# Will this change to a Trainium2 kernel pass its check?

The kernel runs 3 model parts in a row (internvit, dcn, santa) on the 8 cores of one Trainium2 chip. It is written with Tile and Bass and kept as a source tree under src/, which a build step joins into one file. The check builds it, runs it in the instruction-level simulator with the race detector on, and compares the outputs with a reference. The source before the change passes.

## The change

~~~diff
--- a/src/internvit/front.py
+++ b/src/internvit/front.py
@@ -56,12 +56,12 @@
         6: [lambda: vectors(env, units.plain)],
         17: [lambda: env.exchange.scatter(sb["iv_mixr0"][:], sb["iv_mixT"][:, 0])],
         19: [lambda: proj.residual(env, 0, units.plain)],
-        21: [lambda: fold.gain(env)],
-        22: [lambda: proj.residual(env, 1, units.plain)],
-        23: folds,
-        25: [first.project, lambda: env.stream.enter("iv_attend0", depth=8, behind="proj0")],
-        28: [first.center],
-        30: [first.send],
+        22: [first.project, lambda: env.stream.enter("iv_attend0", depth=8, behind="proj0")],
+        23: [lambda: fold.gain(env)],
+        24: [first.center],
+        26: [first.send],
+        28: [lambda: proj.residual(env, 1, units.plain)],
+        29: folds,
     }
     for k in range(TICKS):
         units.tick(k)
--- a/src/internvit/plan.py
+++ b/src/internvit/plan.py
@@ -51,6 +51,6 @@
     out += halves("iv_part", [128, 8, 8, 64], BF16, down, ("dcn_first", "sa_norm"))
     out += halves("iv_recv", [128, 8, 512], BF16, ("iv_proj1", "dcn_deep2"), finish)
     out += halves("iv_yT", [128, 8, 64], BF16, finish, ("sa_norm", "sa_norm"))
-    out += halves("iv_rows", [64, 1024], BF16, ("sa_norm", "sa_norm"), ("sa_finish", "sa_finish"))
+    out += halves("iv_rows", [64, 1024], BF16, ("dcn_deep2", "sa_norm"), ("sa_finish", "sa_finish"))
     return out
 
--- a/src/schedule.py
+++ b/src/schedule.py
@@ -35,7 +35,7 @@
         weights = iv_weights.weights(ins) + dcn_weights.weights(ins) + sa_weights.weights(ins)
         bufs = consts.buffers(STAGES[0], STAGES[-1]) + vectors.buffers(STAGES[0], STAGES[-1])
         bufs += iv_plan.buffers() + dcn_plan.buffers() + sa_plan.buffers()
-        bufs += [landing.buffer("sa_norm", "sa_finish") for landing in LANDING.values()]
+        bufs += [landing.buffer("dcn_deep2" if n == "y0_0" else "sa_norm", "sa_finish") for n, landing in LANDING.items()]
         bufs += [b for w in weights for b in w.buffers()]
         env = Env(tc, ins, outs, Arena(pool, STAGES, bufs), Banks(psum))
         env.stream.add(iv_weights.first_loads(ins), weights)
@@ -51,12 +51,13 @@
         with env.exchange.open([sb[n][:] for n in ("dcn_xT", "dcn_hid1r", "dcn_x1r")], 3, "third"):
             second_perceptron(env)
             dcn_columns(env)
-        with env.exchange.open([sb["sa_hall"][:], sb["iv_recv1"][:]], 2, "fourth"):
+        with env.exchange.open([sb["sa_hall"][:], sb["iv_recv1"][:], sb["y0_0"][:]], 3, "fourth"):
             send_part(env, 1)
+            send_rows(env, "y0_0", "iv_rows0", [finish.turn_rows(env, 0, env.banks.ring(7))])
             columns, deep = dcn_tokens(env)
             sa_norm.apply(env, env.banks.ring(6, 7))
             env.exchange.gather(sb["sa_hall"][:], sb["sa_h"][:], "R p c t -> S p R c t")
-        with env.exchange.open([sb["sa_recv"][:]] + [sb[n][:] for n in LANDING], 5, "fifth"):
+        with env.exchange.open([sb[n][:] for n in ("sa_recv", "y0_1", "y1", "y2")], 4, "fifth"):
             santa(env, rows_of_y0_and_y1(env, columns, deep))
 def setup(env):
     env.tables.use(LN_EXP)
@@ -76,13 +77,13 @@
 def first_perceptron(env):
     ring, small = (0, 1, 2, 3, 4, 5), env.banks.ring(6, 7)
     second = front.Project(env, 1, small)
+    mlp.up(env, 0, ring, (0, 1))
     second.project()
-    mlp.up(env, 0, ring, (0,))
     env.stream.enter("iv_attend0", "iv_proj0", "iv_proj1", "iv_up0", depth=4, behind="proj1")
+    mlp.up(env, 0, ring, (2,))
     second.center()
-    mlp.up(env, 0, ring, (1,))
+    mlp.up(env, 0, ring, (3,))
     second.send()
-    mlp.up(env, 0, ring, (2, 3))
     mlp.down(env, 0, ring)
     send_part(env, 0)
 def second_perceptron(env):
@@ -112,17 +113,14 @@
     dcn_rest.join(env, columns, deep, sa_config.MINE)
     return columns, deep
 def rows_of_y0_and_y1(env, columns, deep):
-    turned = [finish.turn_rows(env, 0, env.banks.ring(6))]
     finish.total(env, 1, env.banks.ring(7))
     for others in sa_config.OTHERS:
         dcn_rest.join(env, columns, deep, others)
-    turned.append(finish.turn_rows(env, 1, env.banks.ring(7)))
-    return turned + dcn_output.turn_rows(env, env.banks.ring(3, 4))
-def send_rows(env, turned):
-    for name, rows, banks in (("y0_0", "iv_rows0", turned[:1]), ("y0_1", "iv_rows1", turned[1:2]), ("y1", "dcn_rows", turned[2:])):
-        for g, ps in enumerate(banks):
-            env.nc.scalar.copy(env.sb[rows][:, g * 1024 : (g + 1) * 1024], ps[:].rearrange("p c d -> p (c d)"))
-        send(env, name, rows)
+    return [finish.turn_rows(env, 1, env.banks.ring(7))] + dcn_output.turn_rows(env, env.banks.ring(3, 4))
+def send_rows(env, name, rows, turned):
+    for g, ps in enumerate(turned):
+        env.nc.scalar.copy(env.sb[rows][:, g * 1024 : (g + 1) * 1024], ps[:].rearrange("p c d -> p (c d)"))
+    send(env, name, rows)
 def send(env, name, rows):
     slots = [LANDING[name].slot(env.sb, rank) for rank in range(CORES)]
     env.exchange.send_to_zero(slots, env.sb[name][:], env.sb[rows][:])
@@ -132,14 +130,14 @@
     warm.keep(env, 5, 10, sb["sa_wup_0"][:, 0, 0:512])
     sa_mlp.up(env, ring, range(1))
     env.stream.enter("sa_norm", "sa_up", "sa_down", depth=4)
-    send_rows(env, turned)
+    send_rows(env, "y0_1", "iv_rows1", turned[:1])
+    send_rows(env, "y1", "dcn_rows", turned[1:])
     sa_mlp.up(env, ring, range(1, 8))
     sa_mlp.down(env, (0, 1, 2, 3, 4, 5))
     env.exchange.scatter(sb["sa_recv"][:], sb["sa_part"][:].rearrange("p s n t -> p s (n t)"))
-    store(env, [(LANDING["y0_0"], env.outs[0], CUTS[0]), (LANDING["y0_1"], env.outs[0], CUTS[1])])
+    store(env, [(LANDING["y0_0"], env.outs[0], CUTS[0]), (LANDING["y0_1"], env.outs[0], CUTS[1]), (LANDING["y1"], env.outs[1], CUTS[0])])
     warm.keep(env, 6, 14, sb["sa_wdown_0"][:, 0, 0:512])
     sa_finish.total(env, env.banks.ring(7))
-    store(env, [(LANDING["y1"], env.outs[1], CUTS[0])], "sa_total")
     sa_finish.rows(env, small)
     send(env, "y2", "sa_rows")
     store(env, [(LANDING["y2"], env.outs[2], [(0, 24, 0)])])
~~~

## Review

The diff moves the send of y0_0 from the fifth exchange to the fourth and starts iv_rows0 and the y0_0 landing at dcn_deep2. This look reads src/schedule.py, the file with most hunks: which stages exist, in which order do the engines get the moved work, and where do the exchange counts stand?

~~~text
$ cat -n src/schedule.py | sed -n '1,80p'
1	from contextlib import ExitStack
2	from src.common import consts, vectors, warm
3	from src.common.arena import Arena
4	from src.common.banks import Banks
5	from src.common.env import Env
6	from src.common.kinds import ENG, PSUM
7	from src.common.tables import LN_EXP
8	from src.common.outputs import Landing, store
9	from src.common.rank import CORES
10	from src.common.tokens import CUTS
11	from src.dcn import config as dcn_config
12	from src.dcn import first as dcn_first
13	from src.dcn import output as dcn_output
14	from src.dcn import plan as dcn_plan
15	from src.dcn import rest as dcn_rest
16	from src.dcn import weights as dcn_weights
17	from src.internvit import config as iv_config
18	from src.internvit import finish, front, mlp, qkv
19	from src.internvit import plan as iv_plan
20	from src.internvit import weights as iv_weights
21	from src.santa import config as sa_config
22	from src.santa import finish as sa_finish
23	from src.santa import mlp as sa_mlp
24	from src.santa import norm as sa_norm
25	from src.santa import plan as sa_plan
26	from src.santa import weights as sa_weights
27	STAGES = ["load", "iv_norm", "iv_attend0", "iv_proj0", "iv_proj1", "iv_up0", "iv_down0"]
28	STAGES += ["iv_up1", "iv_finish0", "iv_down1", "dcn_first", "dcn_deep2", "dcn_cross1", "dcn_deep3", "dcn_join"]
29	STAGES += ["sa_norm", "sa_up", "sa_down", "sa_finish"]
30	LANDING = {n: Landing(n, rows, width) for n, rows, width in (("y0_0", 64, 1024), ("y0_1", 64, 1024), ("y1", 64, 2048), ("y2", 24, 2048))}
31	def run(tc, ins, outs):
32	    with ExitStack() as stack:
33	        pool = stack.enter_context(tc.tile_pool(name="arena", bufs=1))
34	        psum = stack.enter_context(tc.tile_pool(name="banks", bufs=1, space=PSUM))
35	        weights = iv_weights.weights(ins) + dcn_weights.weights(ins) + sa_weights.weights(ins)
36	        bufs = consts.buffers(STAGES[0], STAGES[-1]) + vectors.buffers(STAGES[0], STAGES[-1])
37	        bufs += iv_plan.buffers() + dcn_plan.buffers() + sa_plan.buffers()
38	        bufs += [landing.buffer("sa_norm", "sa_finish") for landing in LANDING.values()]
39	        bufs += [b for w in weights for b in w.buffers()]
40	        env = Env(tc, ins, outs, Arena(pool, STAGES, bufs), Banks(psum))
41	        env.stream.add(iv_weights.first_loads(ins), weights)
42	        sb = env.sb
43	        stack.enter_context(tc.manual_schedule(engines={ENG.PE, ENG.Activation, ENG.DVE, ENG.Pool}))
44	        setup(env)
45	        with env.exchange.open([sb["iv_mixr0"][:], sb["iv_mixr1"][:], sb["iv_h2all0"][:]], 3, "first"):
46	            units = front.keys_and_values(env)
47	            folds = [lambda: dcn_first.fold(env, "dcn_wd1"), lambda: dcn_first.fold(env, "dcn_wc0"), lambda: dcn_first.bias_plus_one(env)]
48	            front.attention(env, units, folds)
49	        with env.exchange.open([sb["iv_h2all1"][:], sb["iv_recv0"][:]], 2, "second"):
50	            first_perceptron(env)
51	        with env.exchange.open([sb[n][:] for n in ("dcn_xT", "dcn_hid1r", "dcn_x1r")], 3, "third"):
52	            second_perceptron(env)
53	            dcn_columns(env)
54	        with env.exchange.open([sb["sa_hall"][:], sb["iv_recv1"][:]], 2, "fourth"):
55	            send_part(env, 1)
56	            columns, deep = dcn_tokens(env)
57	            sa_norm.apply(env, env.banks.ring(6, 7))
58	            env.exchange.gather(sb["sa_hall"][:], sb["sa_h"][:], "R p c t -> S p R c t")
59	        with env.exchange.open([sb["sa_recv"][:]] + [sb[n][:] for n in LANDING], 5, "fifth"):
60	            santa(env, rows_of_y0_and_y1(env, columns, deep))
61	def setup(env):
62	    env.tables.use(LN_EXP)
63	    env.stream.enter("load", depth=8)
64	    iv_weights.early_columns(env)
65	    qkv.prepare(env)
66	    for page, prefix, names in (
67	        (0, "internvit", iv_config.VECTORS),
68	        (0, "dcn", dcn_config.VECTORS),
69	        (1, "dcn", dcn_config.MORE_VECTORS),
70	        (1, "santa", sa_config.VECTORS),
71	    ):
72	        for v in names:
73	            env.vectors.load(page, f"{prefix}_{v}", env.ins[f"{prefix}_{v}"][:], env.nc.gpsimd)
74	    iv_weights.own_rows(env)
75	    env.stream.enter("iv_norm", depth=8)
76	def first_perceptron(env):
77	    ring, small = (0, 1, 2, 3, 4, 5), env.banks.ring(6, 7)
78	    second = front.Project(env, 1, small)
79	    second.project()
80	    mlp.up(env, 0, ring, (0,))
~~~

Lines 27-29 put dcn_deep2 four stages before sa_norm, and lines 54-60 show y0_0 landing in the fifth exchange before the change. The engine order of the moved work is not yet shown in full. This look reads on in src/schedule.py: what stands before and after the moved turn_rows, send_rows and store, and which banks and stream stages surround them?

~~~text
$ cat -n src/schedule.py | sed -n '76,155p'
76	def first_perceptron(env):
77	    ring, small = (0, 1, 2, 3, 4, 5), env.banks.ring(6, 7)
78	    second = front.Project(env, 1, small)
79	    second.project()
80	    mlp.up(env, 0, ring, (0,))
81	    env.stream.enter("iv_attend0", "iv_proj0", "iv_proj1", "iv_up0", depth=4, behind="proj1")
82	    second.center()
83	    mlp.up(env, 0, ring, (1,))
84	    second.send()
85	    mlp.up(env, 0, ring, (2, 3))
86	    mlp.down(env, 0, ring)
87	    send_part(env, 0)
88	def second_perceptron(env):
89	    ring, small = (0, 1, 2, 3, 4, 5), env.banks.ring(6, 7)
90	    mlp.up(env, 1, ring)
91	    finish.total(env, 0, small)
92	    env.exchange.gather(env.sb["dcn_xT"][:], env.sb["iv_yT0"][:], "R p c t -> S p R c t")
93	    mlp.down(env, 1, ring)
94	def send_part(env, half):
95	    env.exchange.scatter(env.sb[f"iv_recv{half}"][:], env.sb[f"iv_part{half}"][:].rearrange("p s n t -> p s (n t)"))
96	def dcn_columns(env):
97	    ring = env.banks.ring(0, 1, 2, 3, 4, 5)
98	    sb = env.sb
99	    dcn_first.own_columns(env)
100	    dcn_first.deep(env, ring)
101	    env.exchange.scatter(sb["dcn_hid1r"][:], sb["dcn_hid1"][:])
102	    dcn_first.cross(env, ring)
103	    env.exchange.scatter(sb["dcn_x1r"][:], sb["dcn_x1"][:])
104	def dcn_tokens(env):
105	    ring, small = env.banks.ring(0, 1, 2, 3, 4, 5), env.banks.ring(6, 7)
106	    dcn_rest.deep2(env, ring)
107	    env.stream.enter("iv_down0", "iv_up1", "iv_finish0", "iv_down1", "dcn_first", "dcn_deep2", depth=8, behind="dcn_wd2")
108	    columns = dcn_rest.cross1(env, ring, small)
109	    env.stream.enter("dcn_cross1", depth=8, behind="dcn_wc1")
110	    deep = dcn_rest.deep3(env, ring)
111	    env.stream.enter("dcn_deep3", "dcn_join", depth=8, behind="dcn_wd3")
112	    dcn_rest.join(env, columns, deep, sa_config.MINE)
113	    return columns, deep
114	def rows_of_y0_and_y1(env, columns, deep):
115	    turned = [finish.turn_rows(env, 0, env.banks.ring(6))]
116	    finish.total(env, 1, env.banks.ring(7))
117	    for others in sa_config.OTHERS:
118	        dcn_rest.join(env, columns, deep, others)
119	    turned.append(finish.turn_rows(env, 1, env.banks.ring(7)))
120	    return turned + dcn_output.turn_rows(env, env.banks.ring(3, 4))
121	def send_rows(env, turned):
122	    for name, rows, banks in (("y0_0", "iv_rows0", turned[:1]), ("y0_1", "iv_rows1", turned[1:2]), ("y1", "dcn_rows", turned[2:])):
123	        for g, ps in enumerate(banks):
124	            env.nc.scalar.copy(env.sb[rows][:, g * 1024 : (g + 1) * 1024], ps[:].rearrange("p c d -> p (c d)"))
125	        send(env, name, rows)
126	def send(env, name, rows):
127	    slots = [LANDING[name].slot(env.sb, rank) for rank in range(CORES)]
128	    env.exchange.send_to_zero(slots, env.sb[name][:], env.sb[rows][:])
129	def santa(env, turned):
130	    ring, small = (0, 1, 2, 5), env.banks.ring(6, 7)
131	    sb = env.sb
132	    warm.keep(env, 5, 10, sb["sa_wup_0"][:, 0, 0:512])
133	    sa_mlp.up(env, ring, range(1))
134	    env.stream.enter("sa_norm", "sa_up", "sa_down", depth=4)
135	    send_rows(env, turned)
136	    sa_mlp.up(env, ring, range(1, 8))
137	    sa_mlp.down(env, (0, 1, 2, 3, 4, 5))
138	    env.exchange.scatter(sb["sa_recv"][:], sb["sa_part"][:].rearrange("p s n t -> p s (n t)"))
139	    store(env, [(LANDING["y0_0"], env.outs[0], CUTS[0]), (LANDING["y0_1"], env.outs[0], CUTS[1])])
140	    warm.keep(env, 6, 14, sb["sa_wdown_0"][:, 0, 0:512])
141	    sa_finish.total(env, env.banks.ring(7))
142	    store(env, [(LANDING["y1"], env.outs[1], CUTS[0])], "sa_total")
143	    sa_finish.rows(env, small)
144	    send(env, "y2", "sa_rows")
145	    store(env, [(LANDING["y2"], env.outs[2], [(0, 24, 0)])])
~~~

Lines 80-85 show up group 1 of half 0 running after the stream.enter of line 81; the change puts groups 0 and 1 before it. Hazards so far: up group 1 weights not loaded yet, arena bytes of iv_rows0 and y0_0 shared from dcn_deep2 on, exchange counts, and bank 7 reuse. This look opens src/internvit/weights.py, imported at line 20: which stage loads the up weights, and which names gate them?

~~~text
$ cat -n src/internvit/weights.py | sed -n '1,60p'
1	from src.common.kinds import ds, repeat
2	from src.common.stream import Weight
3	from src.common.tokens import CUTS
4	def first_loads(ins):
5	    x = [(f"iv_x{t}", ins["internvit_x"][t * 128 : (t + 1) * 128, :]) for t in range(8)]
6	    w = [(f"iv_w{n}", ins[f"internvit_w_{n}"][:, :].rearrange("(p c) n -> p c n", c=8)) for n in "kqv"]
7	    return x[:4] + w + x[4:]
8	def weights(ins):
9	    return [
10	        Weight("iv_wo", ins["internvit_w_o"], "iv_proj0", "iv_proj1"),
11	        Weight("iv_wup", ins["internvit_w_up"], "iv_up0", "iv_up1", per=2),
12	        Weight("iv_wdown", ins["internvit_w_down"], "iv_down0", "iv_down1"),
13	    ]
14	def early_columns(env):
15	    nc, ins, raw = env.nc, env.ins, env.sb["iv_early_raw"]
16	    for i, n in enumerate(("g_a", "b_a")):
17	        nc.scalar.dma_start(out=raw[:, 8 * i : 8 * i + 8], in_=ins[f"internvit_{n}"][:].rearrange("(p c) -> p c", c=8))
18	    for i, n in enumerate(("b_k", "b_q")):
19	        nc.scalar.dma_start(out=raw[:, 16 + i : 17 + i], in_=ins[f"internvit_{n}"][:].unsqueeze(1))
20	    nc.scalar.dma_start(out=env.sb["iv_bv"][:], in_=repeat(ins["internvit_b_v"][:], 0, 128))
21	    nc.vector.tensor_copy(env.sb["iv_early"][:], raw[:])
22	def own_rows(env):
23	    me = env.rank.on(env.nc.gpsimd)
24	    x = env.ins["internvit_x"]
25	    for b in (0, 1):
26	        for first, n, row in CUTS[b]:
27	            env.nc.gpsimd.dma_start(out=env.sb["iv_own"][first : first + n, b, :], in_=x[ds(me * n + row, n), :])
~~~

Lines 8-13 give iv_wup the stage names iv_up0 and iv_up1, with per=2, and iv_wo the names iv_proj0 and iv_proj1; they do not show what triggers the loads, which src.common.stream (imported at line 2) likely decides. The lookup covers src/common for enter, behind, depth and start placement: where is a weight load issued, and how does the arena place a buffer against another's last stage?

~~~text
$ grep -rnE 'behind|depth|def |class |bounds|dependency|add_dep|release|\.tile\(' src/common
src/common/tokens.py:3:def pick(full, half, first, n, row):
src/common/transpose.py:1:def turn(env, out, in_):
src/common/warm.py:1:def keep(env, bank, times, moving):
src/common/outputs.py:5:class Landing:
src/common/outputs.py:6:    def __init__(self, name, rows, width):
src/common/outputs.py:11:    def buffer(self, first, last):
src/common/outputs.py:13:    def slot(self, sb, rank):
src/common/outputs.py:16:    def store(self, env, out, cuts, behind):
src/common/outputs.py:22:                if behind:
src/common/outputs.py:23:                    env.order.hold(dma.ins, behind)
src/common/outputs.py:24:def store(env, jobs, behind=None):
src/common/outputs.py:27:            landing.store(env, out, cuts, behind)
src/common/arena.py:7:class Buf:
src/common/arena.py:8:    def __init__(self, name, shape, dtype, first, last, need=None, early=None):
src/common/arena.py:11:    def bytes(self):
src/common/arena.py:16:class Plan:
src/common/arena.py:17:    def __init__(self, bufs, stages, seed):
src/common/arena.py:31:    def put(self, b, born):
src/common/arena.py:46:def best_plan(bufs, stages, tries=200):
src/common/arena.py:50:class Arena:
src/common/arena.py:51:    def __init__(self, pool, stages, bufs):
src/common/arena.py:57:    def __getitem__(self, name):
src/common/arena.py:60:            self.tiles[name] = self.pool.tile(b.shape, b.dtype, name=name, tag=name, offset=self.plan.offset[name])
src/common/banks.py:3:class Banks:
src/common/banks.py:4:    def __init__(self, pool):
src/common/banks.py:7:    def take(self, bank, shape, dtype=F32):
src/common/banks.py:13:        return self.pool.tile(list(shape), dtype, name=f"{tag}_{self.count}", tag=tag, offset=bank * BANK_BYTES)
src/common/banks.py:14:    def ring(self, *ids):
src/common/banks.py:16:class Ring:
src/common/banks.py:17:    def __init__(self, banks, ids):
src/common/banks.py:19:    def next(self, shape, dtype=F32):
src/common/stream.py:5:class Weight:
src/common/stream.py:6:    def __init__(self, name, w, need, last, per=1, early="load"):
src/common/stream.py:10:    def buffers(self):
src/common/stream.py:13:    def loads(self):
src/common/stream.py:17:class Stream:
src/common/stream.py:18:    def __init__(self, env):
src/common/stream.py:23:    def add(self, first, weights):
src/common/stream.py:26:    def chunk(self, name, c):
src/common/stream.py:29:    def enter(self, *stages, depth=1, behind=None):
(112 lines in all)
~~~

The list points to src/common/stream.py lines 5-29 for enter and Weight, and src/common/arena.py for placement and lazy tile creation at line 60; it does not show what issues a load. This look reads stream.py: on which queue do the loads go, what does enter with depth and behind issue, and may mlp.up group 1 meet an unloaded iv_wup chunk?

~~~text
$ cat -n src/common/stream.py | sed -n '1,60p'
1	from collections import Counter
2	from src.common.arena import Buf
3	from src.common.kinds import BF16
4	RING = 8
5	class Weight:
6	    def __init__(self, name, w, need, last, per=1, early="load"):
7	        self.name, self.w, self.per = name, w, per
8	        self.k, self.n = w.shape
9	        self.early, self.need, self.last = early, need, last
10	    def buffers(self):
11	        shape = [128, self.per, self.n]
12	        return [Buf(f"{self.name}_{i}", shape, BF16, None, self.last, self.need, self.early) for i in range(self.k // 128 // self.per)]
13	    def loads(self):
14	        rows = 128 * self.per
15	        for i in range(self.k // rows):
16	            yield f"{self.name}_{i}", self.w[i * rows : (i + 1) * rows, :].rearrange("(c p) n -> p c n", p=128)
17	class Stream:
18	    def __init__(self, env):
19	        self.env = env
20	        self.sems = [env.tc.alloc_semaphore(f"stream{i}") for i in range(RING)]
21	        self.turn = 0
22	        self.waiting, self.per = [], {}
23	    def add(self, first, weights):
24	        self.per = {w.name: w.per for w in weights}
25	        self.waiting = first + [load for w in weights for load in w.loads()]
26	    def chunk(self, name, c):
27	        per = self.per[name]
28	        return self.env.sb[f"{name}_{c // per}"][:, c % per, :]
29	    def enter(self, *stages, depth=1, behind=None):
30	        born = self.env.sb.plan.born
31	        now = [(self.env.sb[name][:], src) for name, src in self.waiting if born[name] in stages]
32	        self.waiting = [(name, src) for name, src in self.waiting if born[name] not in stages]
33	        if now:
34	            self.issue(now, depth, behind, f"stream_{stages[-1]}")
35	    def issue(self, loads, depth, behind, name):
36	        nc, counts, flying, done = self.env.nc, Counter(), [], {}
37	        with self.env.tc.tile_critical(name=name, done=done) as section:
38	            if behind:
39	                self.env.order.hold(section, behind)
40	            for out, src in loads:
41	                if len(flying) >= depth:
42	                    nc.sync.wait_ge(*flying[-depth])
43	                sem = self.sems[self.turn % RING]
44	                self.turn += 1
45	                counts[sem.num] += 16
46	                nc.sync.dma_start(out=out, in_=src).then_inc(sem, 16)
47	                flying.append((sem, counts[sem.num]))
48	                done[flying[-1]] = [out]
~~~

The same list points to src/common/arena.py lines 7-60, where Buf takes first, last, need and early, and the Plan chooses offsets. This look reads that file: how are weights with an early stage placed, when are two buffers allowed the same bytes, and what turns an overlap of offsets into a wait between the old and the new tile?

~~~text
$ cat -n src/common/arena.py | sed -n '1,70p'
1	import random
2	from src.common.kinds import size_of
3	ALIGN = 64
4	SMALL = 2048
5	PROLOGUE = 2
6	LIMIT = 207 * 1024
7	class Buf:
8	    def __init__(self, name, shape, dtype, first, last, need=None, early=None):
9	        self.name, self.shape, self.dtype, self.first, self.last = name, list(shape), dtype, first, last
10	        self.need, self.early = need, early
11	    def bytes(self):
12	        n = size_of(self.dtype)
13	        for d in self.shape[1:]:
14	            n *= d
15	        return -(-n // ALIGN) * ALIGN
16	class Plan:
17	    def __init__(self, bufs, stages, seed):
18	        self.at = {s: i for i, s in enumerate(stages)}
19	        self.stages = stages
20	        self.placed, self.offset, self.born = [], {}, {}
21	        fixed = [b for b in bufs if b.first is not None]
22	        random.Random(seed).shuffle(fixed)
23	        fixed.sort(key=lambda b: (self.at[b.last] < PROLOGUE, -b.bytes()))
24	        fits = all(self.put(b, self.at[b.first]) for b in fixed)
25	        born, self.lateness = 0, 0 if fits else float("inf")
26	        for b in bufs if fits else ():
27	            if b.first is None:
28	                tries = range(max(born, self.at[b.early]), self.at[b.need] + 1)
29	                born = next((s for s in tries if self.put(b, s)), len(stages))
30	                self.lateness += born * b.bytes() if born < len(stages) else float("inf")
31	    def put(self, b, born):
32	        last, n = self.at[b.last], b.bytes()
33	        assert born <= last, b.name
34	        busy = sorted((o, o + m) for o, m, lo, hi in self.placed if lo <= last and born <= hi)
35	        gaps, end = [], 0
36	        for o, e in busy + [(LIMIT, LIMIT)]:
37	            if o - end >= n:
38	                gaps.append((end, o))
39	            end = max(end, e)
40	        if not gaps:
41	            return False
42	        spot = gaps[-1][1] - n if n < SMALL and b.first is not None else gaps[0][0]
43	        self.placed.append((spot, n, born, last))
44	        self.offset[b.name], self.born[b.name] = spot, self.stages[born]
45	        return True
46	def best_plan(bufs, stages, tries=200):
47	    plan = min((Plan(bufs, stages, seed) for seed in range(tries)), key=lambda p: p.lateness)
48	    assert plan.lateness < float("inf"), "arena: no plan fits"
49	    return plan
50	class Arena:
51	    def __init__(self, pool, stages, bufs):
52	        self.pool = pool
53	        self.bufs = {b.name: b for b in bufs}
54	        assert len(self.bufs) == len(bufs), "two buffers of one name"
55	        self.plan = best_plan(bufs, stages)
56	        self.tiles = {}
57	    def __getitem__(self, name):
58	        if name not in self.tiles:
59	            b = self.bufs[name]
60	            self.tiles[name] = self.pool.tile(b.shape, b.dtype, name=name, tag=name, offset=self.plan.offset[name])
61	        return self.tiles[name]
~~~

stream.py lines 29-34 issue just the loads whose planned birth stage is among the named ones, and arena.py lines 34-42 give bytes by stage overlap, so earlier iv_rows0 and y0_0 may shift births and offsets. How the tiles wait was not shown. The diff hunk on src/internvit/plan.py leads here: which tiles live across dcn_deep2, and until when do they hold bytes?

~~~text
$ cat -n src/internvit/plan.py | sed -n '1,56p'
1	from src.common.arena import Buf
2	from src.common.kinds import BF16, F32
3	def halves(name, shape, dtype, first, last):
4	    return [Buf(f"{name}{b}", shape, dtype, first[b], last[b]) for b in (0, 1)]
5	def buffers():
6	    out = [
7	        Buf("iv_h", [128, 4, 1024], BF16, "iv_norm", "iv_norm"),
8	        Buf("iv_stats", [128, 8, 2, 6], F32, "iv_norm", "iv_norm"),
9	        Buf("iv_mv", [128, 8, 2], F32, "iv_norm", "iv_norm"),
10	        Buf("iv_rstd", [128, 8, 2], F32, "iv_norm", "iv_norm"),
11	        Buf("iv_hT", [128, 8, 1024], BF16, "iv_norm", "iv_norm"),
12	        Buf("iv_wq", [128, 8, 128], BF16, "load", "iv_norm"),
13	        Buf("iv_wk", [128, 8, 128], BF16, "load", "iv_norm"),
14	        Buf("iv_wv", [128, 8, 128], BF16, "load", "iv_norm"),
15	        Buf("iv_bv", [128, 128], BF16, "load", "iv_norm"),
16	        Buf("iv_early_raw", [128, 18], BF16, "load", "iv_norm"),
17	        Buf("iv_early", [128, 18], F32, "load", "iv_norm"),
18	        Buf("iv_v", [128, 8, 256], BF16, "load", "iv_proj0"),
19	        Buf("iv_mixT", [128, 2, 8, 64], BF16, "iv_attend0", "iv_down0"),
20	        Buf("iv_own", [64, 2, 1024], BF16, "load", "iv_proj0"),
21	        Buf("iv_lsb_a", [128, 8], F32, "load", "iv_proj1"),
22	        Buf("iv_lsb_m", [128, 8], F32, "load", "iv_proj1"),
23	        Buf("iv_bm", [128, 8], BF16, "iv_norm", "iv_norm"),
24	        Buf("iv_bup", [128, 4], F32, "iv_norm", "iv_up1"),
25	    ]
26	    out += [Buf("iv_inv", [128, 2, 512], F32, "iv_attend0", "iv_proj0")]
27	    out += [Buf(f"iv_pt{i}", [128, 512], BF16, "iv_attend0", "iv_proj0") for i in range(4)]
28	    out += [Buf(f"iv_tops{u}", [128, 4, 2], F32, "load", "iv_proj0") for u in range(4)]
29	    out += [Buf(f"iv_x{t}", [128, 1024], BF16, "load", "iv_norm") for t in range(8)]
30	    for h in (0, 1):
31	        out += [
32	            Buf(f"iv_q{h}", [128, 1024], BF16, "load", "iv_proj0"),
33	            Buf(f"iv_k{h}", [128, 1024], BF16, "load", "iv_proj0"),
34	            Buf(f"iv_max{h}", [128, 4, 65], BF16, "load", "iv_proj0"),
35	        ]
36	    proj, up, down, finish = (("iv_proj0", "iv_proj1"), ("iv_up0", "iv_up1"), ("iv_down0", "iv_down1"), ("iv_finish0", "sa_norm"))
37	    normed = ("iv_proj0", "iv_down0")
38	    out += halves("iv_mixr", [128, 8, 64], BF16, ("load", "load"), proj)
39	    out += halves("iv_xb", [128, 8, 64], F32, ("iv_attend0", "iv_attend0"), normed)
40	    out += halves("iv_xbb", [128, 8, 64], F32, ("iv_attend0", "iv_attend0"), normed)
41	    out += halves("iv_x1", [128, 8, 64], BF16, proj, normed)
42	    out += halves("iv_x1b", [128, 8, 64], F32, proj, finish)
43	    out += halves("iv_c", [128, 8, 64], BF16, proj, normed)
44	    out += halves("iv_sq", [128, 8, 64], BF16, proj, normed)
45	    out += halves("iv_tmp", [128, 8, 64], F32, proj, finish)
46	    out += halves("iv_inv_m", [128, 2, 64], F32, proj, normed)
47	    out += halves("iv_h2", [128, 8, 64], BF16, proj, down)
48	    out += halves("iv_h2all", [128, 8, 8, 64], BF16, ("load", "iv_proj1"), up)
49	    for m in range(4):
50	        out += [Buf(f"iv_hid{b}_{m}", [128, 512], BF16, up[b], down[b]) for b in (0, 1)]
51	    out += halves("iv_part", [128, 8, 8, 64], BF16, down, ("dcn_first", "sa_norm"))
52	    out += halves("iv_recv", [128, 8, 512], BF16, ("iv_proj1", "dcn_deep2"), finish)
53	    out += halves("iv_yT", [128, 8, 64], BF16, finish, ("sa_norm", "sa_norm"))
54	    out += halves("iv_rows", [64, 1024], BF16, ("sa_norm", "sa_norm"), ("sa_finish", "sa_finish"))
55	    return out
~~~

Lines 36, 38 and 49-50 show iv_mixr1 ending at iv_proj1 and iv_hid0_0 to iv_hid0_3 starting at iv_up0; iv_wo also ends at iv_proj1. The diff now puts up groups 0 and 1 ahead of second.project, so a shared byte would be claimed too early. Which lines of src write iv_hid and read iv_wo, iv_mixr and the other tiles of these phases?

~~~text
$ grep -rnE 'iv_hid|iv_mixr|"iv_wo|iv_lsb|iv_wup|iv_bup|"proj|iv_own|iv_xb|fold\.|def (gain|up|project|center|send|residual)|TICKS|\.order\.|stream\.chunk' src/internvit
src/internvit/proj.py:9:    nc.vector.tensor_mul(sb["iv_lsb_a"][:], vec.cols("internvit_ls_a"), vec.cols("internvit_b_o"))
src/internvit/proj.py:10:    nc.vector.tensor_mul(sb["iv_lsb_m"][:], vec.cols("internvit_ls_m"), vec.cols("internvit_b_down"))
src/internvit/proj.py:11:def residual(env, half, ring):
src/internvit/proj.py:15:        turn(env, ps[:, c, :], sb["iv_own"][:, half, c * 128 : (c + 1) * 128])
src/internvit/proj.py:16:    nc.vector.tensor_add(sb[f"iv_xb{half}"][:], ps[:], repeat(sb["iv_lsb_a"][:], 2, OWN))
src/internvit/proj.py:17:    nc.vector.tensor_add(sb[f"iv_xbb{half}"][:], sb[f"iv_xb{half}"][:], repeat(sb["iv_lsb_m"][:], 2, OWN))
src/internvit/proj.py:18:def project(env, half, ring):
src/internvit/proj.py:22:        first = accumulate(nc, ps[:, m, :], [(env.stream.chunk("iv_wo", r)[:, m * 128 : (m + 1) * 128], sb[f"iv_mixr{half}"][:, r, :]) for r in range(8)])
src/internvit/proj.py:24:            env.order.mark(f"proj{half}", first)
src/internvit/proj.py:27:    nc.vector.tensor_add(sb[f"iv_x1{half}"][:], tmp[:], sb[f"iv_xb{half}"][:])
src/internvit/proj.py:30:    env.nc.vector.tensor_add(sb[f"iv_x1b{half}"][:], sb[f"iv_tmp{half}"][:], sb[f"iv_xbb{half}"][:])
src/internvit/proj.py:35:    def center(self):
src/internvit/norm_in.py:11:def center(env, t):
src/internvit/mlp.py:7:def up(env, half, banks, parts=range(4)):
src/internvit/mlp.py:11:        pairs = [(env.stream.chunk("iv_wup", c)[:, m * 128 : (m + 1) * 128], h2[:, :, c, :]) for c in range(CHUNKS)]
src/internvit/mlp.py:12:        out, bias = sb[f"iv_hid{half}_{m}"][:], sb["iv_bup"][:, m : m + 1]
src/internvit/mlp.py:14:    env.pipeline.run(f"iv_up{half}_{parts[0]}", groups, banks, weights(env, "iv_wup") + [h2[:]], [sb["iv_bup"][:]])
src/internvit/mlp.py:18:    hid = [sb[f"iv_hid{half}_{k}"][:] for k in range(4)]
src/internvit/mlp.py:20:        pairs = [(env.stream.chunk("iv_wdown", k)[:, n * 128 : (n + 1) * 128], hid[k]) for k in range(4)]
src/internvit/front.py:3:from src.internvit.scores import TICKS, Attention
src/internvit/front.py:7:    def project(self):
src/internvit/front.py:10:    def center(self):
src/internvit/front.py:12:    def send(self):
src/internvit/front.py:21:    fold.bias(env, ring)
src/internvit/front.py:57:        17: [lambda: env.exchange.scatter(sb["iv_mixr0"][:], sb["iv_mixT"][:, 0])],
src/internvit/front.py:59:        21: [lambda: fold.gain(env)],
src/internvit/front.py:62:        25: [first.project, lambda: env.stream.enter("iv_attend0", depth=8, behind="proj0")],
src/internvit/front.py:66:    for k in range(TICKS):
src/internvit/front.py:71:    env.exchange.scatter(sb["iv_mixr1"][:], sb["iv_mixT"][:, 1])
src/internvit/plan.py:20:        Buf("iv_own", [64, 2, 1024], BF16, "load", "iv_proj0"),
src/internvit/plan.py:21:        Buf("iv_lsb_a", [128, 8], F32, "load", "iv_proj1"),
src/internvit/plan.py:22:        Buf("iv_lsb_m", [128, 8], F32, "load", "iv_proj1"),
src/internvit/plan.py:24:        Buf("iv_bup", [128, 4], F32, "iv_norm", "iv_up1"),
src/internvit/plan.py:38:    out += halves("iv_mixr", [128, 8, 64], BF16, ("load", "load"), proj)
src/internvit/plan.py:39:    out += halves("iv_xb", [128, 8, 64], F32, ("iv_attend0", "iv_attend0"), normed)
src/internvit/plan.py:40:    out += halves("iv_xbb", [128, 8, 64], F32, ("iv_attend0", "iv_attend0"), normed)
src/internvit/plan.py:50:        out += [Buf(f"iv_hid{b}_{m}", [128, 512], BF16, up[b], down[b]) for b in (0, 1)]
src/internvit/fold.py:8:        accumulate(nc, ps[:, m : m + 1], [(env.stream.chunk("iv_wup", c)[:, m * 128 : (m + 1) * 128], sb["iv_bm"][:, c : c + 1]) for c in range(CHUNKS)])
src/internvit/fold.py:9:    nc.vector.tensor_add(sb["iv_bup"][:], ps[:], vec.cols("internvit_b_up"))
src/internvit/fold.py:10:def gain(env):
(47 lines in all)
~~~

No line printed so far shows where the tiles lie. arena.py line 60 passes pool.tile a fixed offset when a tile is first named. If iv_hid0_0 or iv_hid0_1 covers iv_mixr1 or iv_wo, the later project reads the older tile. What do the pages in docs say of two tiles with overlapping offsets and of using the older one afterwards?

~~~text
$ grep -rnE 'offset=|overlap.*(tile|slot|offset)|released? .*(tile|slot)|tile.*released|deadlock' docs
(library or docs, not printed)
~~~

The list points to docs/trainium-docs/programming-models/02-tile.md lines 48 to 65: tiles with offsets may overlap, and a first write waits for earlier-written tiles on those bytes. The visible part does not say what a later read of the older tile does. Does the section show whether such a late read of iv_mixr1 or iv_wo would be refused, block for ever, or return the newer bytes?

~~~text
$ cat -n docs/trainium-docs/programming-models/02-tile.md | sed -n '44,72p'
(library or docs, not printed)
~~~

For tiles placed with offset=, the section says that the first write to a tile is held until tiles written earlier on its bytes are used for the last time, and that one instruction reading one tile and writing another on the same bytes ends the compile in a deadlock error. So sharing iv_mixr1 or iv_wo bytes with iv_hid0_0 or iv_hid0_1 would likely close a cycle. arena.py lines 33-42 pack all buffers together: which buffers and weights of src/dcn compete for those bytes, with which stages?

~~~text
$ grep -rnE 'Buf\(|Weight\(|"(load|iv_[a-z0-9]+|dcn_first|dcn_deep2)", "' src/dcn
src/dcn/plan.py:5:        Buf("dcn_bc0p1", [128, 2], F32, "load", "dcn_first"),
src/dcn/plan.py:6:        Buf("dcn_xT", [128, 8, 8, 64], BF16, "iv_up1", "dcn_first"),
src/dcn/plan.py:7:        Buf("dcn_own", [128, 2, 8, 64], BF16, "dcn_first", "dcn_first"),
src/dcn/plan.py:8:        Buf("dcn_hid1", [128, 8, 128], BF16, "dcn_first", "dcn_deep3"),
src/dcn/plan.py:9:        Buf("dcn_hid1r", [128, 8, 128], BF16, "iv_up1", "dcn_deep2"),
src/dcn/plan.py:10:        Buf("dcn_x1", [128, 8, 128], BF16, "dcn_first", "dcn_deep3"),
src/dcn/plan.py:11:        Buf("dcn_x1r", [128, 8, 128], BF16, "iv_up1", "dcn_cross1"),
src/dcn/plan.py:12:        Buf("dcn_hid2", [128, 8, 64], BF16, "dcn_deep2", "dcn_deep3"),
src/dcn/plan.py:13:        Buf("dcn_x2", [128, 16, 64], BF16, "dcn_cross1", "dcn_join"),
src/dcn/plan.py:14:        Buf("dcn_c", [128, 16, 64], BF16, "dcn_cross1", "sa_norm"),
src/dcn/plan.py:15:        Buf("dcn_t", [128, 16, 64], F32, "dcn_join", "sa_norm"),
src/dcn/plan.py:16:        Buf("dcn_sq", [128, 16, 64], BF16, "dcn_cross1", "dcn_join"),
src/dcn/plan.py:17:        Buf("dcn_inv", [128, 2, 64], F32, "dcn_cross1", "sa_norm"),
src/dcn/plan.py:18:        Buf("dcn_y1", [128, 16, 64], BF16, "dcn_join", "sa_finish"),
src/dcn/plan.py:19:        Buf("dcn_rows", [64, 2048], BF16, "sa_norm", "sa_finish"),
src/dcn/weights.py:4:    return [Weight(f"dcn_w{n}", ins[f"dcn_w_{n}"], stage, stage, per) for n, stage, per in USE]
~~~

The lines show no 128-partition buffer of src/dcn ending at iv_proj1; they print no offsets, so sharing by iv_mixr1 stays likely, not proved. The diff also moves y0_0 to the fourth exchange, with 3 and 4 as counts. Which lines of src/common set up open, scatter, gather and send_to_zero, with which semaphores, increments and waits?

~~~text
$ grep -rnE 'send_to_zero|def (open|scatter|gather|send|push|arriv|hold|mark|ready)|sem|wait_ge|then_inc|remote|barrier|clear|tile_critical|expect|count' src/common
src/common/banks.py:6:        self.count = 0
src/common/banks.py:11:        self.count += 1
src/common/banks.py:13:        return self.pool.tile(list(shape), dtype, name=f"{tag}_{self.count}", tag=tag, offset=bank * BANK_BYTES)
src/common/stream.py:20:        self.sems = [env.tc.alloc_semaphore(f"stream{i}") for i in range(RING)]
src/common/stream.py:36:        nc, counts, flying, done = self.env.nc, Counter(), [], {}
src/common/stream.py:37:        with self.env.tc.tile_critical(name=name, done=done) as section:
src/common/stream.py:42:                    nc.sync.wait_ge(*flying[-depth])
src/common/stream.py:43:                sem = self.sems[self.turn % RING]
src/common/stream.py:45:                counts[sem.num] += 16
src/common/stream.py:46:                nc.sync.dma_start(out=out, in_=src).then_inc(sem, 16)
src/common/stream.py:47:                flying.append((sem, counts[sem.num]))
src/common/order.py:6:    def mark(self, name, inst):
src/common/order.py:8:    def hold(self, inst, name):
src/common/exchange.py:8:    def open(self, landing, transfers, stream):
src/common/exchange.py:9:        with self.tc.collective(replica_groups=GROUP, shared_outs=landing, sems=transfers + 1, stream=stream) as self.cc:
src/common/exchange.py:13:            sent = len(self.sources) * self.tc.nc.gpsimd.remote_dma_broadcast_local_sem_inc
src/common/exchange.py:15:                self.cc.wait_inc(self.cc.sems[-1], sent, acquire_for_writing=self.sources, block_collective=True)
src/common/exchange.py:16:    def next_sem(self):
src/common/exchange.py:18:        return self.cc.sems[self.used - 1]
src/common/exchange.py:20:        sem = self.next_sem()
src/common/exchange.py:21:        inc = self.cc.remote_dma_broadcast_einops(out, mine, remote_sem=sem, local_sem=self.cc.sems[-1], **form)
src/common/exchange.py:23:        self.cc.wait_inc(sem, inc, acquire=[out])
src/common/exchange.py:24:    def gather(self, out, mine, pattern="R p f -> S p R f"):
src/common/exchange.py:26:    def scatter(self, out, mine, pattern="R p S f -> S p R f"):
src/common/exchange.py:28:    def send_to_zero(self, slots, whole, mine):
src/common/exchange.py:29:        sem = self.next_sem()
src/common/exchange.py:32:            self.cc.remote_dma(slots[rank], mine, remote_sem=sem, pid=to.pid, routing_id=to.routing_id, dma_engine_mask=to.engines)
src/common/exchange.py:34:                arrivals = sum(Route(arm, 0, sender).engines.bit_count() for sender in range(CORES))
src/common/exchange.py:35:                self.cc.wait_inc(sem, arrivals, acquire=[whole])
src/common/pipeline.py:7:        self.made = env.tc.alloc_semaphore("groups_made")
src/common/pipeline.py:8:        self.empty = {e: env.tc.alloc_semaphore(f"groups_emptied_{e}") for e in ("act", "dve")}
src/common/pipeline.py:12:        counts, last = {"act": 0, "dve": 0}, []
src/common/pipeline.py:14:        with self.env.tc.tile_critical(name=name, done=done):
src/common/pipeline.py:18:                    nc.tensor.wait_ge(*last[i - len(tiles)])
src/common/pipeline.py:22:                mm.then_inc(made, 1)
src/common/pipeline.py:23:                engines[g.engine].wait_ge(made, i + 1)
src/common/pipeline.py:24:                counts[g.engine] += 1
src/common/pipeline.py:25:                g.evacuate(ps[:]).then_inc(empty[g.engine], 1)
src/common/pipeline.py:26:                last.append((empty[g.engine], counts[g.engine]))
src/common/pipeline.py:31:            done.get((empty["act"], counts["act"]), []).extend(act_reads)
~~~

The lines show that each transfer takes its own semaphore (exchange.py lines 16-23 and 28-35), with a count of transfers plus one (line 9); they do not print every body line. Offsets were not printed, so sharing by iv_mixr1 with iv_hid0_0 or iv_hid0_1 is open and weighed as likely. Does the changed kernel build and pass, or does a cycle of tile waits stop it?

## Verdict

1. The change runs mlp.up of half 0, groups 0 and 1, before second.project, moves first.project ahead of fold.gain and residual 1, and sends y0_0 in the fourth exchange.
2. Before, schedule.py line 79 ran project first. That agreed with the stages: iv_wo (weights.py line 10) and iv_mixr1 (plan.py lines 36 and 38) end at iv_proj1, and iv_hid0_0 to iv_hid0_3 start at iv_up0 (lines 49-50).
3. arena.py line 34 lets tiles whose stages do not meet share bytes. iv_mixr1 and the iv_hid0 tiles have 1024 bytes per partition each, and line 42 puts such small tiles at the top of the highest gap, so sharing is likely. No printed line gives the offsets, so it stays open.
4. By 02-tile.md line 48, a first write waits for the last use of older tiles on its bytes. That use is proj.py line 22, now behind up in program order under manual_schedule, while up must write iv_hid0 first. The two would wait on each other.
5. iv_wup: fold.py line 8 reads it before up, so its load is not the risk.
6. Exchange: one semaphore per transfer, exchange.py lines 9 and 16-35; three transfers in the fourth and four in the fifth match the calls. Some body lines were not read.
7. Open: the banks and order in front.py, and the placement of iv_rows0 and y0_0 from dcn_deep2. The risk in step 4 weighs most: deadlock.

Forecast: deadlock.

## The check

~~~text
tile_stack_internvit_dcn_santa.py: 46 modules, 1288 lines
E   concourse.bass_interp.DeadlockException: Deadlock detected!
E   Tile dcn_wc1_14_1277 (needed by I-6190, InstRemoteWaitInc from src/common/stream.py:37) is waiting for a slot of tag 'dcn_wc1_14' (without tag= or offset=, a tile's tag is its name) of pool 'arena' (bufs=1); live tiles on the bytes of that tag's free slots: iv_wo_0_130, iv_wo_1_131.
E   Tile dcn_wd3_0_1279 (needed by I-6192, InstRemoteWaitInc from src/common/stream.py:37) is waiting for a slot of tag 'dcn_wd3_0' (without tag= or offset=, a tile's tag is its name) of pool 'arena' (bufs=1); live tiles on the bytes of that tag's free slots: iv_wo_6_136, iv_wo_7_137.
E   Tile dcn_wc1_15_1278 (needed by I-6191, InstRemoteWaitInc from src/common/stream.py:37) is waiting for a slot of tag 'dcn_wc1_15' (without tag= or offset=, a tile's tag is its name) of pool 'arena' (bufs=1); live tiles on the bytes of that tag's free slots: iv_wo_2_132, iv_wo_3_133.
E   Tile sa_wup_4_2358 (needed by I-6302, InstRemoteWaitInc from src/common/stream.py:37) is waiting for a slot of tag 'sa_wup_4' (without tag= or offset=, a tile's tag is its name) of pool 'arena' (bufs=1); live tiles on the bytes of that tag's free slots: dcn_wc0_0_150.
E   Tile dcn_wd3_3_2349 (needed by I-6293, InstRemoteWaitInc from src/common/stream.py:37) is waiting for a slot of tag 'dcn_wd3_3' (without tag= or offset=, a tile's tag is its name) of pool 'arena' (bufs=1); live tiles on the bytes of that tag's free slots: iv_wup_2_140, iv_wup_3_141.
E   Tile sa_wup_0_2354 (needed by I-6298, InstRemoteWaitInc from src/common/stream.py:37) is waiting for a slot of tag 'sa_wup_0' (without tag= or offset=, a tile's tag is its name) of pool 'arena' (bufs=1); live tiles on the bytes of that tag's free slots: dcn_wd1_0_146.
E   Tile sa_wup_5_2359 (needed by I-6303, InstRemoteWaitInc from src/common/stream.py:37) is waiting for a slot of tag 'sa_wup_5' (without tag= or offset=, a tile's tag is its name) of pool 'arena' (bufs=1); live tiles on the bytes of that tag's free slots: dcn_wc0_1_151.
E   Tile dcn_wd3_5_2351 (needed by I-6295, InstRemoteWaitInc from src/common/stream.py:37) is waiting for a slot of tag 'dcn_wd3_5' (without tag= or offset=, a tile's tag is its name) of pool 'arena' (bufs=1); live tiles on the bytes of that tag's free slots: iv_wdown_2_144, iv_wdown_3_145.
E   Tile dcn_wd3_4_2350 (needed by I-6294, InstRemoteWaitInc from src/common/stream.py:37) is waiting for a slot of tag 'dcn_wd3_4' (without tag= or offset=, a tile's tag is its name) of pool 'arena' (bufs=1); live tiles on the bytes of that tag's free slots: iv_wdown_0_142, iv_wdown_1_143.
E   Tile sa_wup_1_2355 (needed by I-6299, InstRemoteWaitInc from src/common/stream.py:37) is waiting for a slot of tag 'sa_wup_1' (without tag= or offset=, a tile's tag is its name) of pool 'arena' (bufs=1); live tiles on the bytes of that tag's free slots: dcn_wd1_1_147.
E   Tile dcn_wd3_2_2348 (needed by I-6292, InstRemoteWaitInc from src/common/stream.py:37) is waiting for a slot of tag 'dcn_wd3_2' (without tag= or offset=, a tile's tag is its name) of pool 'arena' (bufs=1); live tiles on the bytes of that tag's free slots: iv_wup_0_138, iv_wup_1_139.
E   Tile sa_wdown_2_2741 (needed by I-6320, InstRemoteWaitInc from src/common/stream.py:37) is waiting for a slot of tag 'sa_wdown_2' (without tag= or offset=, a tile's tag is its name) of pool 'arena' (bufs=1); live tiles on the bytes of that tag's free slots: dcn_wd2_10_164, dcn_wd2_11_165.
E   Tile sa_wdown_1_2740 (needed by I-6319, InstRemoteWaitInc from src/common/stream.py:37) is waiting for a slot of tag 'sa_wdown_1' (without tag= or offset=, a tile's tag is its name) of pool 'arena' (bufs=1); live tiles on the bytes of that tag's free slots: dcn_wd2_8_162, dcn_wd2_9_163.
E   Tile sa_wup_15_2738 (needed by I-6317, InstRemoteWaitInc from src/common/stream.py:37) is waiting for a slot of tag 'sa_wup_15' (without tag= or offset=, a tile's tag is its name) of pool 'arena' (bufs=1); live tiles on the bytes of that tag's free slots: dcn_wd2_5_159.
E   Tile sa_wup_13_2736 (needed by I-6315, InstRemoteWaitInc from src/common/stream.py:37) is waiting for a slot of tag 'sa_wup_13' (without tag= or offset=, a tile's tag is its name) of pool 'arena' (bufs=1); live tiles on the bytes of that tag's free slots: dcn_wd2_3_157.
E   Tile sa_wdown_4_2743 (needed by I-6322, InstRemoteWaitInc from src/common/stream.py:37) is waiting for a slot of tag 'sa_wdown_4' (without tag= or offset=, a tile's tag is its name) of pool 'arena' (bufs=1); live tiles on the bytes of that tag's free slots: dcn_wd2_14_168, dcn_wd2_15_169.
E   Tile sa_wdown_3_2742 (needed by I-6321, InstRemoteWaitInc from src/common/stream.py:37) is waiting for a slot of tag 'sa_wdown_3' (without tag= or offset=, a tile's tag is its name) of pool 'arena' (bufs=1); live tiles on the bytes of that tag's free slots: dcn_wd2_12_166, dcn_wd2_13_167.
E   Tile sa_wdown_0_2739 (needed by I-6318, InstRemoteWaitInc from src/common/stream.py:37) is waiting for a slot of tag 'sa_wdown_0' (without tag= or offset=, a tile's tag is its name) of pool 'arena' (bufs=1); live tiles on the bytes of that tag's free slots: dcn_wd2_6_160, dcn_wd2_7_161.
E   Tile sa_wup_12_2735 (needed by I-6314, InstRemoteWaitInc from src/common/stream.py:37) is waiting for a slot of tag 'sa_wup_12' (without tag= or offset=, a tile's tag is its name) of pool 'arena' (bufs=1); live tiles on the bytes of that tag's free slots: dcn_wd2_2_156.
E   Tile sa_wup_14_2737 (needed by I-6316, InstRemoteWaitInc from src/common/stream.py:37) is waiting for a slot of tag 'sa_wup_14' (without tag= or offset=, a tile's tag is its name) of pool 'arena' (bufs=1); live tiles on the bytes of that tag's free slots: dcn_wd2_4_158.
E   Tile sa_wup_10_2733 (needed by I-6312, InstRemoteWaitInc from src/common/stream.py:37) is waiting for a slot of tag 'sa_wup_10' (without tag= or offset=, a tile's tag is its name) of pool 'arena' (bufs=1); live tiles on the bytes of that tag's free slots: dcn_wd2_0_154.
E   Tile sa_wup_11_2734 (needed by I-6313, InstRemoteWaitInc from src/common/stream.py:37) is waiting for a slot of tag 'sa_wup_11' (without tag= or offset=, a tile's tag is its name) of pool 'arena' (bufs=1); live tiles on the bytes of that tag's free slots: dcn_wd2_1_155.
E   Tile sa_wdown_5_2933 (needed by I-6327, InstRemoteWaitInc from src/common/stream.py:37) is waiting for a slot of tag 'sa_wdown_5' (without tag= or offset=, a tile's tag is its name) of pool 'arena' (bufs=1); live tiles on the bytes of that tag's free slots: dcn_wc1_0_170.
E   Tile sa_wdown_7_2935 (needed by I-6329, InstRemoteWaitInc from src/common/stream.py:37) is waiting for a slot of tag 'sa_wdown_7' (without tag= or offset=, a tile's tag is its name) of pool 'arena' (bufs=1); live tiles on the bytes of that tag's free slots: dcn_wc1_2_172.
E   Tile sa_wdown_6_2934 (needed by I-6328, InstRemoteWaitInc from src/common/stream.py:37) is
~~~

## Finding the cause

The check answered that the build stops on a cycle of tile slots, with iv_wo_0 still live when dcn_wc1_14 waits for its bytes. The printed part ends in the middle of a line and names weight loads. The diff hunk on first_perceptron leads here: does check.log name iv_hid0 or another tile that is not a weight load as waiting, and on which live tile?

~~~text
$ grep -rnE 'Tile iv_|iv_mixr|iv_hid|pipeline.py|proj.py|mlp.py|waiting to start|engine|y0_0|iv_rows0' check.log
2:Core 0, ins I-6175, InstRemoteWaitInc from src/common/pipeline.py:14 deadlocked waiting for instruction I-6174, InstRemoteWaitInc from src/common/pipeline.py:14 to start in instruction I-6175
3:Core 0, ins I-6176, InstRemoteWaitInc from src/common/pipeline.py:14 deadlocked waiting for instruction I-6175, InstRemoteWaitInc from src/common/pipeline.py:14 to start in instruction I-6176
4:Core 0, ins I-6177, InstRemoteWaitInc from src/common/pipeline.py:14 deadlocked waiting for instruction I-6176, InstRemoteWaitInc from src/common/pipeline.py:14 to start in instruction I-6177
5:Core 0, ins I-6178, InstRemoteWaitInc from src/common/pipeline.py:14 deadlocked waiting for instruction I-6177, InstRemoteWaitInc from src/common/pipeline.py:14 to start in instruction I-6178
6:Core 0, ins I-6179, InstRemoteWaitInc from src/common/pipeline.py:14 deadlocked waiting for instruction I-6178, InstRemoteWaitInc from src/common/pipeline.py:14 to start in instruction I-6179
7:Core 0, ins I-6180, InstRemoteWaitInc from src/common/pipeline.py:14 deadlocked waiting for instruction I-6179, InstRemoteWaitInc from src/common/pipeline.py:14 to start in instruction I-6180
8:Core 0, ins I-6181, InstRemoteWaitInc from src/common/pipeline.py:14 deadlocked waiting for instruction I-6180, InstRemoteWaitInc from src/common/pipeline.py:14 to start in instruction I-6181
9:Core 0, ins I-6182, InstRemoteWaitInc from src/common/pipeline.py:14 deadlocked waiting for instruction I-6181, InstRemoteWaitInc from src/common/pipeline.py:14 to start in instruction I-6182
10:Core 0, ins I-6183, InstRemoteWaitInc from src/common/pipeline.py:14 deadlocked waiting for instruction I-6182, InstRemoteWaitInc from src/common/pipeline.py:14 to start in instruction I-6183
11:Core 0, ins I-6184, InstNoOp from src/common/pipeline.py:14 deadlocked waiting for instruction I-6175, InstRemoteWaitInc from src/common/pipeline.py:14 to start in instruction I-6184
12:Core 0, ins I-6184, InstNoOp from src/common/pipeline.py:14 deadlocked waiting for instruction I-6179, InstRemoteWaitInc from src/common/pipeline.py:14 to start in instruction I-6184
13:Core 0, ins I-6184, InstNoOp from src/common/pipeline.py:14 deadlocked waiting for instruction I-6183, InstRemoteWaitInc from src/common/pipeline.py:14 to start in instruction I-6184
14:Core 0, ins I-6184, InstNoOp from src/common/pipeline.py:14 deadlocked waiting for instruction I-6176, InstRemoteWaitInc from src/common/pipeline.py:14 to start in instruction I-6184
15:Core 0, ins I-6184, InstNoOp from src/common/pipeline.py:14 deadlocked waiting for instruction I-6180, InstRemoteWaitInc from src/common/pipeline.py:14 to start in instruction I-6184
16:Core 0, ins I-6184, InstNoOp from src/common/pipeline.py:14 deadlocked waiting for instruction I-6177, InstRemoteWaitInc from src/common/pipeline.py:14 to start in instruction I-6184
[cut]
~~~

Lines 2-41 show a chain from the critical section I-1178 of pipeline.py line 14, whose first instruction in the chain is I-6174; no line printed a waiting iv tile, as the 40 lines ran out before the tile messages. Which messages of check.log name an iv tile waiting for a slot or give what I-6174 itself waits for?

~~~text
$ grep -rnE 'Tile iv_|ins I-6174,|needed by I-(1178|617[0-9]|120[0-9])' check.log
32140:E   Tile iv_hid0_0_1173 (needed by I-6174, InstRemoteWaitInc from src/common/pipeline.py:14) is waiting for a slot of tag 'iv_hid0_0' (without tag= or offset=, a tile's tag is its name) of pool 'arena' (bufs=1); live tiles on the bytes of that tag's free slots: iv_mixr1_403.
~~~

Line 32140 of check.log names iv_hid0_0 waiting for the bytes of iv_mixr1, which proj.py line 22 reads. Ending iv_mixr1 and iv_wo later would hold bytes from weight loads; starting iv_hid0 at iv_proj1 would hold less. Which lines of src name iv_proj1 or iv_up0, so that no other tile of these stages is missed?

~~~text
$ grep -rnE 'iv_proj1|iv_up0|iv_up\{' src
src/internvit/mlp.py:14:    env.pipeline.run(f"iv_up{half}_{parts[0]}", groups, banks, weights(env, "iv_wup") + [h2[:]], [sb["iv_bup"][:]])
src/internvit/plan.py:21:        Buf("iv_lsb_a", [128, 8], F32, "load", "iv_proj1"),
src/internvit/plan.py:22:        Buf("iv_lsb_m", [128, 8], F32, "load", "iv_proj1"),
src/internvit/plan.py:36:    proj, up, down, finish = (("iv_proj0", "iv_proj1"), ("iv_up0", "iv_up1"), ("iv_down0", "iv_down1"), ("iv_finish0", "sa_norm"))
src/internvit/plan.py:48:    out += halves("iv_h2all", [128, 8, 8, 64], BF16, ("load", "iv_proj1"), up)
src/internvit/plan.py:52:    out += halves("iv_recv", [128, 8, 512], BF16, ("iv_proj1", "dcn_deep2"), finish)
src/internvit/weights.py:10:        Weight("iv_wo", ins["internvit_w_o"], "iv_proj0", "iv_proj1"),
src/internvit/weights.py:11:        Weight("iv_wup", ins["internvit_w_up"], "iv_up0", "iv_up1", per=2),
src/schedule.py:27:STAGES = ["load", "iv_norm", "iv_attend0", "iv_proj0", "iv_proj1", "iv_up0", "iv_down0"]
src/schedule.py:82:    env.stream.enter("iv_attend0", "iv_proj0", "iv_proj1", "iv_up0", depth=4, behind="proj1")
~~~

The companion lookup asks for the stage names; this one follows the moved turn_rows and store of the diff. The rest of the change must also hold once the cycle is cured. Which lines of src name the landing, store, hold and turn_rows bodies, and what tiles and queues do they use?

~~~text
$ grep -rnE 'turn_rows|def store|dma_start\(|order\.hold|order\.mark|iv_rows|iv_yT|LANDING' src
src/internvit/proj.py:24:            env.order.mark(f"proj{half}", first)
src/internvit/norm_in.py:20:def turn_rows(env, ring):
src/internvit/front.py:28:    pairs = norm_in.turn_rows(env, turns)
src/internvit/front.py:32:    pairs = norm_in.turn_rows(env, turns)
src/internvit/plan.py:53:    out += halves("iv_yT", [128, 8, 64], BF16, finish, ("sa_norm", "sa_norm"))
src/internvit/plan.py:54:    out += halves("iv_rows", [64, 1024], BF16, ("dcn_deep2", "sa_norm"), ("sa_finish", "sa_finish"))
src/internvit/finish.py:12:    nc.vector.tensor_add(sb[f"iv_yT{half}"][:], tmp[:], sb[f"iv_x1b{half}"][:])
src/internvit/finish.py:13:def turn_rows(env, half, ring):
src/internvit/finish.py:16:        turn(env, ps[:, c, :], env.sb[f"iv_yT{half}"][:, c, :])
src/internvit/weights.py:17:        nc.scalar.dma_start(out=raw[:, 8 * i : 8 * i + 8], in_=ins[f"internvit_{n}"][:].rearrange("(p c) -> p c", c=8))
src/internvit/weights.py:19:        nc.scalar.dma_start(out=raw[:, 16 + i : 17 + i], in_=ins[f"internvit_{n}"][:].unsqueeze(1))
src/internvit/weights.py:20:    nc.scalar.dma_start(out=env.sb["iv_bv"][:], in_=repeat(ins["internvit_b_v"][:], 0, 128))
src/internvit/weights.py:27:            env.nc.gpsimd.dma_start(out=env.sb["iv_own"][first : first + n, b, :], in_=x[ds(me * n + row, n), :])
src/internvit/qkv.py:33:    def store(self):
src/schedule.py:30:LANDING = {n: Landing(n, rows, width) for n, rows, width in (("y0_0", 64, 1024), ("y0_1", 64, 1024), ("y1", 64, 2048), ("y2", 24, 2048))}
src/schedule.py:38:        bufs += [landing.buffer("dcn_deep2" if n == "y0_0" else "sa_norm", "sa_finish") for n, landing in LANDING.items()]
src/schedule.py:56:            send_rows(env, "y0_0", "iv_rows0", [finish.turn_rows(env, 0, env.banks.ring(7))])
src/schedule.py:93:    env.exchange.gather(env.sb["dcn_xT"][:], env.sb["iv_yT0"][:], "R p c t -> S p R c t")
src/schedule.py:119:    return [finish.turn_rows(env, 1, env.banks.ring(7))] + dcn_output.turn_rows(env, env.banks.ring(3, 4))
src/schedule.py:125:    slots = [LANDING[name].slot(env.sb, rank) for rank in range(CORES)]
src/schedule.py:133:    send_rows(env, "y0_1", "iv_rows1", turned[:1])
src/schedule.py:138:    store(env, [(LANDING["y0_0"], env.outs[0], CUTS[0]), (LANDING["y0_1"], env.outs[0], CUTS[1]), (LANDING["y1"], env.outs[1], CUTS[0])])
src/schedule.py:143:    store(env, [(LANDING["y2"], env.outs[2], [(0, 24, 0)])])
src/dcn/first.py:19:        env.order.mark(weight, first)
src/dcn/output.py:4:def turn_rows(env, ring):
src/dcn/rest.py:12:        env.order.mark(weight, first)
src/dcn/rest.py:27:        nc.vector.tensor_mul(x2, ps[:], sb["iv_yT0"][:])
src/common/outputs.py:16:    def store(self, env, out, cuts, behind):
src/common/outputs.py:21:                dma = env.nc.sync.dma_start(out=rows[k], in_=env.sb[self.name][at : at + n, :, :])
src/common/outputs.py:23:                    env.order.hold(dma.ins, behind)
src/common/outputs.py:24:def store(env, jobs, behind=None):
src/common/stream.py:39:                self.env.order.hold(section, behind)
src/common/stream.py:46:                nc.sync.dma_start(out=out, in_=src).then_inc(sem, 16)
src/common/vectors.py:17:        queue.dma_start(out=rows, in_=ap.rearrange("(c p) -> c p", p=P))
src/santa/finish.py:13:            env.order.mark("sa_total", part)
~~~

The first grep showed that iv_wo, iv_lsb_a and iv_lsb_m end at iv_proj1 and, with plan.py lines 38 and 50 printed earlier, that iv_mixr1 ends there too and iv_hid0 starts at iv_up0; the second showed where turn_rows, landings, stores and marks stand, which does not settle whether a further cycle exists. With iv_hid0 starting at iv_proj1, does the arena keep those bytes apart, and does the kernel with the early send of y0_0 pass?

check.log line 32140 names iv_hid0_0, needed by I-6174 of the pipeline section (src/common/pipeline.py line 14), waiting for the bytes of the live tile iv_mixr1. The change put mlp.up of half 0, groups 0 and 1, ahead of second.project in first_perceptron of src/schedule.py. plan.py line 38 still ends iv_mixr1 at iv_proj1, and line 50 starts iv_hid0 at iv_up0, so arena.py line 34 let both take the same bytes. The up section must wait for the last use of iv_mixr1, which is the matmul of proj.py line 22 for half 1; that now stands after up in the program order. Neither can start, and the later weight loads, such as dcn_wc1_14 over iv_wo_0, wait behind them.

~~~diff
--- a/src/internvit/plan.py
+++ b/src/internvit/plan.py
@@ -47,7 +47,7 @@
     out += halves("iv_h2", [128, 8, 64], BF16, proj, down)
     out += halves("iv_h2all", [128, 8, 8, 64], BF16, ("load", "iv_proj1"), up)
     for m in range(4):
-        out += [Buf(f"iv_hid{b}_{m}", [128, 512], BF16, up[b], down[b]) for b in (0, 1)]
+        out += [Buf(f"iv_hid{b}_{m}", [128, 512], BF16, ("iv_proj1", "iv_up1")[b], down[b]) for b in (0, 1)]
     out += halves("iv_part", [128, 8, 8, 64], BF16, down, ("dcn_first", "sa_norm"))
     out += halves("iv_recv", [128, 8, 512], BF16, ("iv_proj1", "dcn_deep2"), finish)
     out += halves("iv_yT", [128, 8, 64], BF16, finish, ("sa_norm", "sa_norm"))
~~~

The four iv_hid0 tiles will lie on other bytes than iv_mixr1 and iv_wo, as their stages now meet at iv_proj1. The build will likely find no cycle of tile slots, and the kernel will likely pass, with up still ahead of second.project.

~~~text
tile_stack_internvit_dcn_santa.py: 46 modules, 1288 lines
Relative error of output 0 in the simulator: 3.241e-03
Relative error of output 1 in the simulator: 5.237e-03
Relative error of output 2 in the simulator: 5.907e-03
1 passed
~~~

## Why

The change put mlp.up of half 0, groups 0 and 1, ahead of second.project, while iv_mixr1 still ended at iv_proj1 and iv_hid0_0 started at iv_up0, so src/common/arena.py line 34 let them share bytes. By 02-tile.md (Tile offsets), the first write to a tile placed with offset= waits for the last use of tiles written earlier on its bytes. check.log line 32140 shows iv_hid0_0 waiting on live iv_mixr1, whose reader (src/internvit/proj.py line 22) came after up; the build deadlocked. Starting the iv_hid0 tiles at iv_proj1 was the sole further edit, and that version passed. With iv_hid0_0 starting after iv_mixr1's last stage, second.project before up held and up first failed; with both alive at iv_proj1, up first held.

Read before the verdict: src/schedule.py:1-80, src/schedule.py:76-155, src/internvit/weights.py:1-60, src/common/stream.py:1-60, src/common/arena.py:1-70, src/internvit/plan.py:1-56, docs/trainium-docs/programming-models/02-tile.md:44-72.
